# Will this change to a Trainium2 kernel pass its check?

The kernel runs 3 model parts in a row (gptneo, yuan, nllbd) on the 8 cores of one Trainium2 chip. It is written with Tile and Bass and kept as a source tree under src/, which a build step joins into one file. The check builds it, runs it in the instruction-level simulator with the race detector on, and compares the outputs with a reference. The source before the change passes.

## The change

~~~diff
--- a/src/common/arena.py
+++ b/src/common/arena.py
@@ -17,7 +17,7 @@
     (B, 65536, (("kt", [128, 32, 1024], BF16),)),
     (B, 2048, (("gb3", [6, 1024], BF16),)),
     (D, 24576, (("w_qkv", [128, 3, 8, 512], BF16),)),
-    (B + 2048, 38912, (
+    (B + 16384, 24576, (
         ("mem", [128, 3, 1024], BF16), ("memt", [128, 8, 384], BF16), ("w_ck", [128, 8, 128], BF16), ("w_cv", [128, 8, 128], BF16),
         ("gb_rows", [32, 128], BF16), ("x_own", [128, 256], BF16),
     )),
--- a/src/gptneo/finish.py
+++ b/src/gptneo/finish.py
@@ -2,7 +2,7 @@
 from src.common.names import ACT, BF16, OP
 def emit(k):
     at, sem = k.at, k.sem
-    acc = k.bank[4][:, 0:256]
+    acc = k.bank[0][:, 0:256]
     k.pe.wait_ge(sem["x_own"], 16)
     k.pe.matmul(acc, at["perm"][:, :], at["x_own"][:, :], start=True, stop=False)
     k.pe.matmul(acc, at["ones"][:, :], at["b_down"][:, :], start=False, stop=False)
@@ -20,13 +20,13 @@
     k.pe.wait_ge(sem["vec_dve"], 3)
     for i in range(2):
         k.pe.transpose(
-            k.bank16(5)[:, i * 128 : i * 128 + 128], at["y0"][:, i::2], at["ident"][:, :]
+            k.bank16(1)[:, i * 128 : i * 128 + 128], at["y0"][:, i::2], at["ident"][:, :]
         ).then_inc(sem["sum_pe"], 1)
     k.dve.wait_ge(sem["vec_dve"], 3)
     k.dve.wait_ge(sem["sum_pe"], 3)
     for i in range(2):
         k.dve.tensor_scalar(
-            at["msg0"][:, i * 64 : i * 64 + 64].bitcast(BF16), k.bank16(5)[:, i * 128 : i * 128 + 128],
+            at["msg0"][:, i * 64 : i * 64 + 64].bitcast(BF16), k.bank16(1)[:, i * 128 : i * 128 + 128],
             at["g_next32"][:, i : i + 1], None, op0=OP.mult,
         ).then_inc(sem["sum_dve"], 1)
     k.pool.wait_ge(sem["sum_act"], 1)
--- a/src/nllbd/config.py
+++ b/src/nllbd/config.py
@@ -1,5 +1,4 @@
-from src.gptneo.config import END_LOADS as MEM_LOADS
-from src.yuan.config import LAST_LOADS
+from src.yuan.config import LAST_LOADS, MEM_LOADS
 WIDTH, HEADS, DEPTH, MEMORY, HIDDEN = 1024, 2, 64, 384, 512
 COLS = WIDTH // 8
 EPS, SCALE, NEG = 1e-05, 0.125, -1e30
--- a/src/nllbd/memory.py
+++ b/src/nllbd/memory.py
@@ -6,6 +6,8 @@
     for i in range(config.MEM_LOADS, config.MEM_LOADS + 3):
         k.pe.wait_ge(sem[f"ring{i % RING}"], LOAD * (i // RING + 1))
     k.pe.wait_ge(sem["vec_dve"], vectors.DONE)
+    k.pe.wait_ge(sem["kt_act"], 4)
+    k.pe.wait_ge(sem["kt_dve"], 4)
     for a in range(3):
         if a == 2:
             k.pe.wait_ge(sem["mem_act"], 1)
--- a/src/schedule.py
+++ b/src/schedule.py
@@ -15,11 +15,10 @@
 def gptneo_layer(k):
     stream.batch(k, "rows", load.rows(k), k.act)
     stream.batch(k, "small", load.small(k), k.act)
-    stream.feed(k, 0, load.up(k) + load.down(k) + nllbd_load.memory(k))
-    stream.feed(k, yuan.W_LOADS, yuan_load.projections(k), ahead=2)
     keys_values = yuan_load.keys(k) + yuan_load.values(k)
-    stream.feed(k, yuan.KEY_LOADS, keys_values[:8], ahead=2)
-    stream.feed(k, yuan.KEY_LOADS + 8, keys_values[8:] + nllbd_load.attention(k))
+    stream.feed(k, 0, load.up(k) + load.down(k))
+    stream.feed(k, yuan.KEY_LOADS[0], keys_values[:4] + nllbd_load.memory(k) + yuan_load.projections(k), ahead=2)
+    stream.feed(k, yuan.KEY_LOADS[4], keys_values[4:] + nllbd_load.attention(k))
     consts.make(k)
     k.act.wait_ge(k.sem["boot"], consts.BOOT)
     consts.table(k, ACT.Gelu_apprx_tanh)
@@ -33,7 +32,11 @@
     down.emit(k)
     vectors.emit(k)
     nllbd_vectors.emit(k)
+    for n in range(4):
+        keys.emit(k, n)
     finish.emit(k)
+    for n in range(4, yuan.EARLY):
+        keys.emit(k, n)
     memory.emit(k)
 def yuan_layer(k):
     project.emit(k)
@@ -42,11 +45,11 @@
     consts.causal(k, nllbd.NEG)
     stream.batch(k, "w_o", yuan_load.w_o(k), k.pool)
     exchange.gather(k, k.at["y0_all"][:, :, :], k.at["y0"][:, :], "got_y0")
-    for n in range(34):
+    for n in range(yuan.EARLY, 34):
         if n < 32:
             keys.emit(k, n)
-        if n >= 2:
-            scores.emit(k, n - 2)
+        for m in range(min(2 * (n - yuan.EARLY), n - 2), min(2 * (n - yuan.EARLY) + 2, n - 1)):
+            scores.emit(k, m)
     soft.emit(k)
     values.emit(k)
     output.emit(k)
--- a/src/yuan/config.py
+++ b/src/yuan/config.py
@@ -2,11 +2,12 @@
 WIDTH, HEADS, DEPTH, PAST = 2048, 2, 128, 128
 COLS = WIDTH // 8
 EPS, SCALE = 1e-06, 0.088388348
-FIRST = END_LOADS + 3
-W_LOADS = FIRST
-KEY_LOADS = FIRST + 6
-VALUE_LOADS = FIRST + 22
-LAST_LOADS = FIRST + 38
+EARLY = 8
+MEM_LOADS = END_LOADS + 4
+W_LOADS = END_LOADS + 7
+KEY_LOADS = (*range(END_LOADS, END_LOADS + 4), *range(END_LOADS + 13, END_LOADS + 25))
+VALUE_LOADS = END_LOADS + 25
+LAST_LOADS = END_LOADS + 41
 EIGHT = ("core_a", "core_b", "hbm")
 SHARDS = {
     "yuan_g_a": (EIGHT,),
--- a/src/yuan/keys.py
+++ b/src/yuan/keys.py
@@ -2,9 +2,9 @@
 from src.common.names import ACT, LOAD, RING
 from src.yuan import config
 def emit(k, n):
-    at, sem, i, bank = k.at, k.sem, config.KEY_LOADS + n // 2, 4 + n % 4
+    at, sem, i, bank = k.at, k.sem, config.KEY_LOADS[n // 2], 4 + n % 4
     k.pe.wait_ge(sem[f"ring{i % RING}"], LOAD * (i // RING + 1))
-    if n == 2:
+    if n == 10:
         k.pe.wait_ge(sem["mem_act"], 3)
         k.pe.wait_ge(sem["mem_dve"], 2)
     if n >= 4:
--- a/src/yuan/vectors.py
+++ b/src/yuan/vectors.py
@@ -4,13 +4,13 @@
     at, sem = k.at, k.sem
     k.pe.wait_ge(sem["small"], 16 * SMALL)
     k.pe.wait_ge(sem["cos"], 48)
-    k.pe.wait_ge(sem["up_act"], 2)
-    vectors.spread(k, k.bank[5][:, 0:192], at["turns"][:, :])
+    k.pe.wait_ge(sem["down_act"], 2)
+    vectors.spread(k, k.bank[2][:, 0:192], at["turns"][:, :])
     for i in range(2):
-        mm = vectors.columns(k, k.bank[5][:, 192 + i : 193 + i], at["g_next"], 2, i)
+        mm = vectors.columns(k, k.bank[2][:, 192 + i : 193 + i], at["g_next"], 2, i)
     mm.then_inc(sem["vec_pe"], 1)
     k.dve.wait_ge(sem["vec_pe"], 1)
-    k.dve.tensor_copy(at["cos"][:, :], k.bank[5][:, 0:128]).then_inc(sem["vec_dve"], 1)
-    k.dve.tensor_copy(at["sin"][:, :], k.bank[5][:, 128:192]).then_inc(sem["vec_dve"], 1)
-    k.dve.tensor_copy(at["g_next32"][:, :], k.bank[5][:, 192:194]).then_inc(sem["vec_dve"], 1)
+    k.dve.tensor_copy(at["cos"][:, :], k.bank[2][:, 0:128]).then_inc(sem["vec_dve"], 1)
+    k.dve.tensor_copy(at["sin"][:, :], k.bank[2][:, 128:192]).then_inc(sem["vec_dve"], 1)
+    k.dve.tensor_copy(at["g_next32"][:, :], k.bank[2][:, 192:194]).then_inc(sem["vec_dve"], 1)
 
~~~

## Review

The change moves an arena block, reorders the ring loads, moves PSUM banks and starts eight key groups early. Which offsets and sizes does the arena give its blocks, and who shares the block that moves from B + 2048 to B + 16384?

~~~text
$ cat -n src/common/arena.py | sed -n '1,73p'
1	from math import prod
2	from src.common.names import BF16, F32
3	BASE, END = 16512, 229344
4	A = BASE
5	B = A + 65536
6	D = B + 65536
7	E = D + 24576
8	LANES = (
9	    (A, 65536, (("w_up", [128, 16, 1024], BF16), ("w_down", [128, 8, 2048], BF16))),
10	    (B + 40960, 24576, (
11	        ("x", [128, 2048], BF16), ("h", [128, 2048], BF16), ("ht", [128, 16, 128], BF16),
12	        ("hidt", [128, 8, 128], BF16), ("part", [128, 8, 256], BF16), ("parts", [128, 8, 256], BF16),
13	        ("b_up", [1, 1024], BF16),
14	    )),
15	    (B + 40960, 512, (("y0sq", [128, 256], BF16),)),
16	    (A, 65536, (("kv", [128, 32, 1024], BF16),)),
17	    (B, 65536, (("kt", [128, 32, 1024], BF16),)),
18	    (B, 2048, (("gb3", [6, 1024], BF16),)),
19	    (D, 24576, (("w_qkv", [128, 3, 8, 512], BF16),)),
20	    (B + 2048, 38912, (
21	        ("mem", [128, 3, 1024], BF16), ("memt", [128, 8, 384], BF16), ("w_ck", [128, 8, 128], BF16), ("w_cv", [128, 8, 128], BF16),
22	        ("gb_rows", [32, 128], BF16), ("x_own", [128, 256], BF16),
23	    )),
24	    (D, 24576, (("pick", [8, 8, 128], BF16), ("causal", [128, 128], BF16))),
25	    (B, 65536, (
26	        ("w_att", [128, 4, 8, 128], BF16), ("w_out", [128, 2, 8, 1024], BF16), ("w_up3", [128, 8, 512], BF16),
27	        ("w_down3", [128, 4, 1024], BF16),
28	    )),
29	    (A, 65536, (
30	        ("h3", [128, 1024], BF16), ("ht3", [128, 8, 128], BF16), ("stats3", [128, 2, 6], F32), ("mv3", [128, 2], F32),
31	        ("rstd3", [128, 1], F32), ("qkt", [128, 256], BF16), ("qct", [128, 128], BF16), ("v3", [128, 128], BF16),
32	        ("p3", [128, 2, 384], BF16), ("inv3", [128, 2, 128], BF16), ("pt3", [128, 2, 384], BF16), ("shift3", [128, 2], F32),
33	        ("tot3", [128, 2], F32), ("mixt3", [128, 128], BF16), ("mixtc", [128, 128], BF16), ("x2hi", [128, 1024], BF16), ("x2lo", [128, 1024], BF16),
34	        ("x3", [128, 1024], F32), ("hidt3", [128, 512], BF16), ("part3", [128, 8, 128], BF16), ("x3_own", [128, 128], F32),
35	        ("y2", [128, 128], BF16),
36	    )),
37	    (E, 8192, (*((f"turn{i}", [128, 256], F32) for i in (1, 2, 3, 4)),)),
38	    (E, 8192, (
39	        ("p0", [128, 128], F32), ("p1", [128, 128], F32), ("pn", [128, 256], BF16), ("pt", [128, 256], BF16),
40	        ("pd", [128, 8, 256], BF16),
41	    )),
42	    (E, 8192, (("y1_all", [128, 8, 256], BF16),)),
43	    (E + 8192, 16384, (("spread", [128, 8, 1024], BF16),)),
44	    (E + 8192, 16384, (
45	        ("mixes3", [128, 8, 128], BF16), ("mixesc", [128, 8, 128], BF16), ("parts3", [128, 8, 128], BF16),
46	        ("y2_all", [128, 8, 128], BF16),
47	    )),
48	    (E + 24576, END - E - 24576, (
49	        ("ident", [128, 128], BF16), ("perm", [128, 128], BF16), ("unperm", [128, 128], BF16), ("ones", [1, 128], BF16), ("mhalf", [128, 1], F32), ("spare", [128, 1], F32),
50	        ("gb", [128, 32], F32), ("b_down", [1, 256], BF16),
51	        ("g_next", [1, 256], BF16), ("turns", [1, 192], BF16), ("g_next32", [128, 2], F32), ("stats", [128, 4, 6], F32), ("mv", [128, 2], F32),
52	        ("rstd", [128, 1], F32), ("y0", [128, 256], BF16),
53	        ("msg0", [128, 129], F32), ("msgs0", [128, 8, 129], F32), ("y0_all", [128, 8, 256], BF16),
54	        ("w_o", [128, 16, 256], BF16), ("cos", [128, 128], F32), ("sin", [128, 64], F32),
55	        ("ms", [128, 1], F32), ("rs", [128, 1], F32), ("q16", [128, 256], BF16), ("v16", [128, 256], BF16),
56	        ("s_new", [128, 2], F32), ("p_new", [128, 2], F32), ("shift", [128, 2], F32), ("sum", [128, 2], F32), ("tot", [128, 2], F32),
57	        ("own8", [128, 8], F32), ("rsq", [128, 1], F32), ("diag0", [128, 128], BF16), ("diag1", [128, 128], BF16),
58	        ("mixt", [128, 256], BF16), ("mixes", [128, 8, 256], BF16), ("y1", [128, 256], BF16),
59	        ("gb3f", [128, 6, 8], F32), ("own3t", [128, 7], F32), ("up3t", [128, 4], F32),
60	        ("kct", [128, 384], BF16), ("vc", [128, 384], BF16), ("own3", [7, 128], BF16), ("wide3", [2, 1024], BF16), ("up3", [4, 128], BF16),
61	    )),
62	)
63	def spots():
64	    out = {}
65	    for base, room, tensors in LANES:
66	        at = base
67	        for name, shape, dtype in tensors:
68	            out[name] = (at, shape, dtype)
69	            at += -(-prod(shape[1:]) * (4 if dtype == F32 else 2) // 32) * 32
70	        assert at <= base + room, (tensors[0][0], at - base, room)
71	    return out
72	def place(nc, name, offset, shape, dtype):
73	    return nc.alloc_sbuf_tensor_at(name, shape, dtype, offset=offset)
~~~

The lanes put gb3 at B for 2048 bytes, kt over B to B + 65536, mem with its neighbours in the moved block, and x from B + 40960. How does keys.emit write kt, and where does its wait on mem_act and mem_dve stand?

~~~text
$ cat -n src/yuan/keys.py | sed -n '1,21p'
1	from src.common import pe
2	from src.common.names import ACT, LOAD, RING
3	from src.yuan import config
4	def emit(k, n):
5	    at, sem, i, bank = k.at, k.sem, config.KEY_LOADS + n // 2, 4 + n % 4
6	    k.pe.wait_ge(sem[f"ring{i % RING}"], LOAD * (i // RING + 1))
7	    if n == 2:
8	        k.pe.wait_ge(sem["mem_act"], 3)
9	        k.pe.wait_ge(sem["mem_dve"], 2)
10	    if n >= 4:
11	        k.pe.wait_ge(sem["kt_dve" if n % 2 else "kt_act"], n // 2 - 1)
12	    tiles = [at["kv"][:, n, r * 128 : r * 128 + 128] for r in range(8)]
13	    pe.transposes(k, bank, tiles).then_inc(sem["kt_pe"], 1)
14	    out = at["kt"][:, n, :].rearrange("p (c r s) -> p c r s", c=8, r=8)
15	    tile = k.bank16(bank).rearrange("p (r c s) -> p c r s", c=8, r=8)
16	    if n % 2:
17	        k.dve.wait_ge(sem["kt_pe"], n + 1)
18	        k.dve.tensor_copy(out, tile).then_inc(sem["kt_dve"], 1)
19	    else:
20	        k.act.wait_ge(sem["kt_pe"], n + 1)
21	        k.act.activation(out, tile, ACT.Copy).then_inc(sem["kt_act"], 1)
~~~

In which order does schedule.py emit feeds, layers, keys, scores and memory before the change?

~~~text
$ cat -n src/schedule.py | sed -n '1,80p'
1	from src.common import bias, consts, exchange, pe, stream
2	from src.common.names import ACT
3	from src.gptneo import down, finish, load, norm, up
4	from src.nllbd import attend, memory, merge, mlp, plan, project as nllbd_project
5	from src.nllbd import config as nllbd
6	from src.nllbd import finish as nllbd_finish
7	from src.nllbd import load as nllbd_load
8	from src.nllbd import norm as nllbd_norm
9	from src.nllbd import vectors as nllbd_vectors
10	from src.yuan import keys, output, project, rotate, scores, soft, values, vectors
11	from src.yuan import config as yuan
12	from src.yuan import load as yuan_load
13	def flat(k, name):
14	    return k.at[name][:, :, :].rearrange("p a c -> p (a c)")
15	def gptneo_layer(k):
16	    stream.batch(k, "rows", load.rows(k), k.act)
17	    stream.batch(k, "small", load.small(k), k.act)
18	    stream.feed(k, 0, load.up(k) + load.down(k) + nllbd_load.memory(k))
19	    stream.feed(k, yuan.W_LOADS, yuan_load.projections(k), ahead=2)
20	    keys_values = yuan_load.keys(k) + yuan_load.values(k)
21	    stream.feed(k, yuan.KEY_LOADS, keys_values[:8], ahead=2)
22	    stream.feed(k, yuan.KEY_LOADS + 8, keys_values[8:] + nllbd_load.attention(k))
23	    consts.make(k)
24	    k.act.wait_ge(k.sem["boot"], consts.BOOT)
25	    consts.table(k, ACT.Gelu_apprx_tanh)
26	    norm.emit(k)
27	    stream.batch(k, "cos", yuan_load.small(k), k.pool)
28	    stream.batch(k, "small3", nllbd_load.small(k), k.pool)
29	    load.own_columns(k)
30	    consts.later(k)
31	    up.emit(k)
32	    consts.table(k, ACT.Exp)
33	    down.emit(k)
34	    vectors.emit(k)
35	    nllbd_vectors.emit(k)
36	    finish.emit(k)
37	    memory.emit(k)
38	def yuan_layer(k):
39	    project.emit(k)
40	    rotate.emit(k)
41	    bias.make(k)
42	    consts.causal(k, nllbd.NEG)
43	    stream.batch(k, "w_o", yuan_load.w_o(k), k.pool)
44	    exchange.gather(k, k.at["y0_all"][:, :, :], k.at["y0"][:, :], "got_y0")
45	    for n in range(34):
46	        if n < 32:
47	            keys.emit(k, n)
48	        if n >= 2:
49	            scores.emit(k, n - 2)
50	    soft.emit(k)
51	    values.emit(k)
52	    output.emit(k)
53	def attention(k):
54	    at, sem = k.at, k.sem
55	    stream.feed(k, nllbd.O_LOADS[0], nllbd_load.wide(k))
56	    x = flat(k, "y1_all")[:, 0:1024]
57	    banks = [k.bank[4][:, :], k.bank[5][:, :]]
58	    k.pe.wait_ge(sem["causal"], 2)
59	    nllbd_norm.emit(k, 0, [x[:, 0:512], x[:, 512:1024]], [("got_y1", exchange.ALL)] * 2)
60	    nllbd_project.own(k)
61	    k.pe.wait_ge(sem["proj_act"], 2)
62	    k.pe.wait_ge(sem["proj_dve"], 1)
63	    attend.emit(
64	        k, 0, at["qkt"][:, 0:128], at["qkt"][:, 128:256], [at["v3"]], nllbd_vectors.own(k, "b_v"),
65	        at["mixt3"][:, :], at["mixes3"][:, :, :], "got_mix3",
66	    )
67	    merge.emit(k, 0, at["mixes3"], "got_mix3", [x])
68	    nllbd_norm.emit(k, 1, banks, [("merge_pe", 1), ("merge_pe", 2)])
69	    nllbd_project.cross(k)
70	    k.pe.wait_ge(sem["proj_act"], 3)
71	    vc = [at["vc"][:, j * 128 : j * 128 + 128] for j in range(3)]
72	    attend.emit(
73	        k, 1, at["qct"][:, :], at["kct"][:, :], vc, nllbd_vectors.own(k, "b_cv"), at["mixtc"][:, :], at["mixesc"][:, :, :],
74	        "got_mixc",
75	    )
76	    merge.split(k)
77	    k.dve.nop().then_inc(sem["att_done"], 1)
78	    k.pool.wait_ge(sem["sent"], 7 * exchange.SENT)
79	    k.pool.nop().then_inc(sem["att_sent"], 1)
80	    nllbd_load.arrived(k)
~~~

keys.emit transposes kv at A into kt at B through banks 4 to 7, and kv shares A with w_up and w_down. What does stream.feed wait for before a load, and what does ahead do?

~~~text
$ cat -n src/common/stream.py | sed -n '1,11p'
1	from src.common.names import LOAD, RING
2	def feed(k, first, loads, ahead=4):
3	    for i, (dst, src, gate) in enumerate(loads, first):
4	        if gate:
5	            k.sp.wait_ge(k.sem[gate[0]], gate[1])
6	        if i >= ahead:
7	            k.sp.wait_ge(k.sem[f"ring{(i - ahead) % RING}"], LOAD * ((i - ahead) // RING + 1))
8	        k.sp.dma_start(dst, src).then_inc(k.sem[f"ring{i % RING}"], LOAD)
9	def batch(k, sem, loads, engine):
10	    for dst, src in loads:
11	        engine.dma_start(dst, src).then_inc(k.sem[sem], 16)
~~~

The same order is needed on the producer side: which waits do the key, value and projection loads of yuan carry, and into which tiles do they write?

~~~text
$ cat -n src/yuan/load.py | sed -n '1,20p'
1	def blocks(past):
2	    return past[:, :, :, :].rearrange("(g f) h (p r) e -> (f h p) g (r e)", f=4, r=8)
3	def projections(k):
4	    out = []
5	    for c, n in enumerate("qkv"):
6	        src = k.ins[f"yuan_w_{n}"][:, :].rearrange("(r p i) n -> p r (i n)", p=128, i=2)
7	        out += [(k.at["w_qkv"][:, c, r : r + 4, :], src[:, r : r + 4, :], None) for r in (0, 4)]
8	    return out
9	def keys(k):
10	    past, gates = blocks(k.ins["yuan_k_past"]), {0: ("up_pe", 2), 16: ("down_pe", 4)}
11	    return [(k.at["kv"][:, n : n + 2, :], past[:, n : n + 2, :], gates.get(n)) for n in range(0, 32, 2)]
12	def values(k):
13	    past = blocks(k.ins["yuan_v_past"])
14	    return [(k.at["kv"][:, n : n + 2, :], past[:, n : n + 2, :], ("kt_pe", n + 2)) for n in range(0, 32, 2)]
15	def small(k):
16	    cos, sin = k.ins["yuan_cos"][0:1, :], k.ins["yuan_sin"][0:1, :]
17	    return [(k.at["turns"][:, 64 * i : 64 * i + 64], src) for i, src in enumerate((cos, cos, sin))]
18	def w_o(k):
19	    src = k.ins["yuan_w_o"][:, :].rearrange("(t p) n -> p t n", p=128)
20	    return [(k.at["w_o"][:, t : t + 4, :], src[:, t : t + 4, :]) for t in (0, 4, 8, 12)]
~~~

The memory loads move from ahead of the projections to behind four key loads. Which waits do the loads of nllbd memory and attention carry, and into which tiles do they write?

~~~text
$ cat -n src/nllbd/load.py | sed -n '1,31p'
1	from src.common.names import LOAD, RING
2	from src.nllbd import config
3	def small(k):
4	    vec = lambda n: k.ins[f"nllbd_{n}"][:]
5	    out = []
6	    for u, n in enumerate(config.NORMS):
7	        out += [(k.at["gb3"][2 * u + i : 2 * u + i + 1, :], vec(f"{c}_{n}").unsqueeze(0)) for i, c in enumerate("gb")]
8	    out += [(k.at["own3"][i : i + 1, :], vec(n).unsqueeze(0)) for i, n in enumerate(config.OWN)]
9	    out += [(k.at["wide3"][i : i + 1, :], vec(n).unsqueeze(0)) for i, n in enumerate(config.WIDE)]
10	    return out + [(k.at["up3"][:, :], vec("b_up").rearrange("(j n) -> j n", n=128))]
11	SMALL = 16
12	def tiles(k, n, t=8):
13	    return k.ins[f"nllbd_{n}"][:, :].rearrange("(p t) n -> p t n", t=t)
14	def memory(k):
15	    out = [(k.at["mem"][:, :, :], k.ins["nllbd_mem"][:, :].rearrange("(p a) c -> p a c", a=3), None)]
16	    return out + [(k.at[n][:, :, :], tiles(k, n), None) for n in ("w_ck", "w_cv")]
17	def attention(k):
18	    names = "w_q", "w_k", "w_v", "w_cq"
19	    return [(k.at["w_att"][:, i, :, :], tiles(k, n), ("sc_pe", 2)) for i, n in enumerate(names)]
20	def wide(k):
21	    out = []
22	    for u, n, gate in ((0, "w_o", None), (1, "w_co", ("got_mix3", 16))):
23	        src = k.ins[f"nllbd_{n}"][:, :].rearrange("(t p) n -> p t n", p=128)
24	        out += [(k.at["w_out"][:, u, t : t + 2, :], src[:, t : t + 2, :], gate) for t in (0, 2, 4, 6)]
25	    up, down = tiles(k, "w_up"), k.ins["nllbd_w_down"][:, :].rearrange("(t p) n -> p t n", p=128)
26	    out += [(k.at["w_up3"][:, t : t + 4, :], up[:, t : t + 4, :], None) for t in (0, 4)]
27	    return out + [(k.at["w_down3"][:, t : t + 2, :], down[:, t : t + 2, :], None) for t in (0, 2)]
28	def arrived(k):
29	    for i in range(config.O_LOADS[0], config.O_LOADS[0] + 12):
30	        k.sp.wait_ge(k.sem[f"ring{i % RING}"], LOAD * (i // RING + 1))
31	    k.sp.nop().then_inc(k.sem["att_loads"], 1)
~~~

key loads gate on up_pe 2 at n 0 and down_pe 4 at n 16, attention loads on sc_pe 2, and ahead bounds the loads in flight. Open hazards: banks 0, 1, 2 and 4 to 7, gb3 under kt[0], kv over w_up, mem under kt[8] onward. Which banks does down use and when are they read?

~~~text
$ cat -n src/gptneo/down.py | sed -n '1,27p'
1	from src.common import exchange
2	from src.common.names import ACT, LOAD, RING
3	from src.gptneo import config
4	def emit(k):
5	    at, sem = k.at, k.sem
6	    for j in range(8):
7	        i = config.DOWN_LOADS + j
8	        k.pe.wait_ge(sem[f"ring{i % RING}"], LOAD * (i // RING + 1))
9	        k.pe.wait_ge(sem["up_act"], 1 + j // 4)
10	        for n in range(4):
11	            mm = k.pe.matmul(
12	                k.bank[n][:, :], at["hidt"][:, j, :], at["w_down"][:, j, n * 512 : n * 512 + 512],
13	                start=j == 0, stop=j == 7,
14	            )
15	            if j == 7:
16	                mm.then_inc(sem["down_pe"], 1)
17	    for n in range(4):
18	        out = at["part"][:, 2 * n : 2 * n + 2, :].rearrange("p a c -> p (a c)")
19	        if n % 2 == 0:
20	            k.act.wait_ge(sem["down_pe"], n + 1)
21	            k.act.activation(out, k.bank[n][:, :], ACT.Copy).then_inc(sem["down_act"], 1)
22	        else:
23	            k.dve.wait_ge(sem["down_pe"], n + 1)
24	            k.dve.tensor_copy(out, k.bank[n][:, :]).then_inc(sem["down_dve"], 1)
25	    k.pool.wait_ge(sem["down_act"], 2)
26	    k.pool.wait_ge(sem["down_dve"], 2)
27	    exchange.scatter(k, at["parts"][:, :, :], at["part"][:, :, :], "got_parts")
~~~

The count up_pe of up gates the early key loads. Which banks does up use, where does up_pe rise, and which reads of w_up come before it?

~~~text
$ cat -n src/gptneo/up.py | sed -n '1,33p'
1	from src.common.names import ACT, LOAD, RING
2	from src.gptneo import config
3	from src.gptneo.load import SMALL
4	def emit(k):
5	    at, sem = k.at, k.sem
6	    for t in range(16):
7	        i = config.UP_LOADS + t // 2
8	        k.pe.wait_ge(sem[f"ring{i % RING}"], LOAD * (i // RING + 1))
9	        if t // 4 % 2 == 0:
10	            k.pe.wait_ge(sem["n1_act"], t // 8 * 4 + t % 4 + 1)
11	        else:
12	            k.pe.wait_ge(sem["n1_dve"], 12 + t // 8 * 4 + t % 4 + 1)
13	        for j in range(8):
14	            k.pe.matmul(
15	                k.bank[4 + j // 4][:, j % 4 * 128 : j % 4 * 128 + 128],
16	                at["w_up"][:, t, j * 128 : j * 128 + 128], at["ht"][:, t, :],
17	                start=t == 0 and j % 4 == 0, stop=False, skip_group_check=True,
18	            )
19	    k.pe.wait_ge(sem["small"], 16 * SMALL)
20	    for j in range(8):
21	        mm = k.pe.matmul(
22	            k.bank[4 + j // 4][:, j % 4 * 128 : j % 4 * 128 + 128],
23	            at["b_up"][:, j * 128 : j * 128 + 128], at["ones"][:, :],
24	            start=False, stop=j % 4 == 3, skip_group_check=True,
25	        )
26	        if j % 4 == 3:
27	            mm.then_inc(sem["up_pe"], 1)
28	    for half in range(2):
29	        k.act.wait_ge(sem["up_pe"], half + 1)
30	        k.act.activation(
31	            at["hidt"][:, 4 * half : 4 * half + 4, :], k.bank[4 + half][:, :].rearrange("p (j n) -> p j n", j=4),
32	            ACT.Gelu_apprx_tanh,
33	        ).then_inc(sem["up_act"], 1)
~~~

finish moves from banks 4 and 5 to 0 and 1 and now stands between keys 3 and 4. Which waits does finish hold before it writes bank 0, and which engines read its banks?

~~~text
$ cat -n src/gptneo/finish.py | sed -n '1,34p'
1	from src.common import exchange
2	from src.common.names import ACT, BF16, OP
3	def emit(k):
4	    at, sem = k.at, k.sem
5	    acc = k.bank[4][:, 0:256]
6	    k.pe.wait_ge(sem["x_own"], 16)
7	    k.pe.matmul(acc, at["perm"][:, :], at["x_own"][:, :], start=True, stop=False)
8	    k.pe.matmul(acc, at["ones"][:, :], at["b_down"][:, :], start=False, stop=False)
9	    k.pe.wait_ge(sem["got_parts"], exchange.ALL)
10	    for r in range(8):
11	        mm = k.pe.matmul(acc, at["perm"][:, :], at["parts"][:, r, :], start=False, stop=r == 7)
12	    mm.then_inc(sem["sum_pe"], 1)
13	    k.dve.wait_ge(sem["sum_pe"], 1)
14	    k.dve.tensor_copy(at["y0"][:, :], acc).then_inc(sem["sum_dve"], 1)
15	    k.act.wait_ge(sem["sum_dve"], 1)
16	    k.act.activation(
17	        at["y0sq"][:, :], at["y0"][:, :], ACT.Square, accum_out=at["msg0"][:, 128:129]
18	    ).then_inc(sem["sum_act"], 1)
19	    k.pe.wait_ge(sem["sum_dve"], 1)
20	    k.pe.wait_ge(sem["vec_dve"], 3)
21	    for i in range(2):
22	        k.pe.transpose(
23	            k.bank16(5)[:, i * 128 : i * 128 + 128], at["y0"][:, i::2], at["ident"][:, :]
24	        ).then_inc(sem["sum_pe"], 1)
25	    k.dve.wait_ge(sem["vec_dve"], 3)
26	    k.dve.wait_ge(sem["sum_pe"], 3)
27	    for i in range(2):
28	        k.dve.tensor_scalar(
29	            at["msg0"][:, i * 64 : i * 64 + 64].bitcast(BF16), k.bank16(5)[:, i * 128 : i * 128 + 128],
30	            at["g_next32"][:, i : i + 1], None, op0=OP.mult,
31	        ).then_inc(sem["sum_dve"], 1)
32	    k.pool.wait_ge(sem["sum_act"], 1)
33	    k.pool.wait_ge(sem["sum_dve"], 3)
34	    exchange.gather(k, at["msgs0"][:, :, :], at["msg0"][:, :], "got_y0t")
~~~

yuan vectors moves to bank 2 with a wait on down_act 2, and nllbd vectors follows. Which banks do the nllbd vectors use, who reads gb3, and what does DONE count?

~~~text
$ cat -n src/nllbd/vectors.py | sed -n '1,25p'
1	from src.common import vectors
2	from src.common.names import OP
3	from src.nllbd import config
4	from src.nllbd.load import SMALL
5	DONE = 8
6	def emit(k):
7	    at, sem, bank = k.at, k.sem, k.bank[3]
8	    k.pe.wait_ge(sem["small3"], 16 * SMALL)
9	    k.pe.wait_ge(sem["down_dve"], 2)
10	    for t in range(8):
11	        vectors.columns(k, bank[:, 6 * t : 6 * t + 6], at["gb3"], 8, t)
12	    vectors.columns(k, bank[:, 48:55], at["own3"], 1, 0)
13	    vectors.columns(k, bank[:, 56:60], at["up3"], 1, 0).then_inc(sem["vec_pe"], 1)
14	    k.dve.wait_ge(sem["vec_pe"], 2)
15	    k.dve.tensor_copy(at["gb3f"][:, :, :], bank[:, 0:48].rearrange("p (t u) -> p u t", u=6)).then_inc(sem["vec_dve"], 1)
16	    k.dve.tensor_copy(at["up3t"][:, :], bank[:, 56:60]).then_inc(sem["vec_dve"], 1)
17	    k.dve.tensor_copy(at["own3t"][:, :], bank[:, 48:55]).then_inc(sem["vec_dve"], 1)
18	    for n in ("b_q", "b_cq"):
19	        i = config.OWN.index(n)
20	        col = at["own3t"][:, i : i + 1]
21	        k.dve.wait_ge(sem["vec_dve"], 6)
22	        k.dve.tensor_scalar(col, col, config.SCALE, None, op0=OP.mult).then_inc(sem["vec_dve"], 1)
23	def own(k, name):
24	    i = config.OWN.index(name)
25	    return k.at["own3t"][:, i : i + 1]
~~~

memory gains waits on kt_act 4 and kt_dve 4. Which banks does memory write, who reads them, and when do mem_act and mem_dve rise?

~~~text
$ cat -n src/nllbd/memory.py | sed -n '1,32p'
1	from src.common import pe
2	from src.common.names import ACT, LOAD, RING
3	from src.nllbd import config, vectors
4	def emit(k):
5	    at, sem = k.at, k.sem
6	    for i in range(config.MEM_LOADS, config.MEM_LOADS + 3):
7	        k.pe.wait_ge(sem[f"ring{i % RING}"], LOAD * (i // RING + 1))
8	    k.pe.wait_ge(sem["vec_dve"], vectors.DONE)
9	    for a in range(3):
10	        if a == 2:
11	            k.pe.wait_ge(sem["mem_act"], 1)
12	        pe.transposes(k, 6 + a % 2, [at["mem"][:, a, t::8] for t in range(8)]).then_inc(sem["mem_pe"], 1)
13	        out = at["memt"][:, :, a * 128 : a * 128 + 128]
14	        tile = k.bank16(6 + a % 2).rearrange("p (t n) -> p t n", t=8)
15	        if a % 2:
16	            k.dve.wait_ge(sem["mem_pe"], a + 1)
17	            k.dve.tensor_copy(out, tile).then_inc(sem["mem_dve"], 1)
18	        else:
19	            k.act.wait_ge(sem["mem_pe"], a + 1)
20	            k.act.activation(out, tile, ACT.Copy).then_inc(sem["mem_act"], 1)
21	    k.pe.wait_ge(sem["mem_act"], 2)
22	    k.pe.wait_ge(sem["mem_dve"], 1)
23	    keys = k.bank[7][:, 0:384]
24	    pe.chain(k, keys, [(at["w_ck"][:, t, :], at["memt"][:, t, :]) for t in range(8)]).then_inc(sem["mem_pe"], 1)
25	    for a in range(3):
26	        pairs = [(at["memt"][:, t, a * 128 : a * 128 + 128], at["w_cv"][:, t, :]) for t in range(8)]
27	        mm = pe.chain(k, k.bank[6][:, a * 128 : a * 128 + 128], pairs)
28	    mm.then_inc(sem["mem_pe"], 1)
29	    k.act.wait_ge(sem["mem_pe"], 4)
30	    k.act.activation(at["kct"][:, :], keys, ACT.Identity, bias=vectors.own(k, "b_ck")).then_inc(sem["mem_act"], 1)
31	    k.dve.wait_ge(sem["mem_pe"], 5)
32	    k.dve.tensor_copy(at["vc"][:, :], k.bank[6][:, 0:384]).then_inc(sem["mem_dve"], 1)
~~~

After memory comes project, and key 8 follows rotate on the PE. Which banks does yuan project write, what does it wait for, and who reads bank 1?

~~~text
$ cat -n src/yuan/project.py | sed -n '1,30p'
1	from src.common import exchange
2	from src.common.names import ACT, BF16, LOAD, OP, RING
3	from src.yuan import config
4	BANKS = 3, 0, 1
5	def emit(k):
6	    at, sem = k.at, k.sem
7	    k.dve.wait_ge(sem["got_y0t"], exchange.ALL)
8	    k.dve.tensor_reduce(at["ms"][:, :], at["msgs0"][:, :, 128], axis=k.x_axis, op=OP.add).then_inc(sem["rms"], 1)
9	    k.dve.wait_ge(sem["rms"], 1)
10	    k.dve.tensor_scalar(
11	        at["ms"][:, :], at["ms"][:, :], 1.0 / config.WIDTH, config.EPS, op0=OP.mult, op1=OP.add
12	    ).then_inc(sem["rms"], 1)
13	    k.pool.wait_ge(sem["rms"], 2)
14	    k.pool.tensor_tensor(at["rs"][:, :], at["ms"][:, :], at["mhalf"][:, :], OP.pow).then_inc(sem["rms"], 1)
15	    k.dve.wait_ge(sem["rms"], 3)
16	    k.dve.tensor_scalar(at["rsq"][:, :], at["rs"][:, :], config.SCALE, None, op0=OP.mult).then_inc(sem["rms"], 1)
17	    k.pe.wait_ge(sem["got_y0t"], exchange.ALL)
18	    for t in range(16):
19	        xt = at["msgs0"][:, t // 2, t % 2 * 64 : t % 2 * 64 + 64].bitcast(BF16)
20	        for c in range(3):
21	            i = config.W_LOADS + 2 * c + t // 8
22	            if t % 8 == 0:
23	                k.pe.wait_ge(sem[f"ring{i % RING}"], LOAD * (i // RING + 1))
24	            w = at["w_qkv"][:, c, t // 2, t % 2 * 256 : t % 2 * 256 + 256]
25	            mm = k.pe.matmul(k.bank[BANKS[c]][:, 0:256], xt, w, start=t == 0, stop=t == 15)
26	            if t == 15:
27	                mm.then_inc(sem["qkv_pe"], 1)
28	    k.act.wait_ge(sem["rms"], 3)
29	    k.act.wait_ge(sem["qkv_pe"], 3)
30	    k.act.activation(at["v16"][:, :], k.bank[BANKS[2]][:, 0:256], ACT.Copy, scale=at["rs"][:, :]).then_inc(sem["qkv_act"], 1)
~~~

The up and down reads of banks 0 to 5 are awaited on the PE by up_act, down_act and down_dve. No hazard was found firing. Does the changed kernel pass?

## Verdict

1. The change loads four key blocks after down, transposes keys 0 to 7 around finish, moves mem to B + 16384, finish to banks 0 and 1, and yuan vectors to bank 2.
2. Memory: kt[0] to kt[7] end at B + 8 * 2048 = B + 16384, where mem starts. They cover gb3, whose PE reads precede key 0; kt_pe follows them. mem is read on the PE before key 8, memt before key 11, x_own in finish before key 16. kv[0:8] replaces w_up after up_pe 2; kv[16] still waits for down_pe 4.
3. Banks 4 and 5: down waits for up_act 2 before key 0. Banks 6 and 7: memory waits for kt_act 4 and kt_dve 4. Key 10 waits for mem_act 3 and mem_dve 2.
4. Banks 0 to 2: down_act 2 and down_dve 2 precede the new writes. The heaviest risk is bank 1, read by the DVE in finish and written by project. kt_dve 4 comes from key 7, behind that read on the DVE, so memory closes it.
5. Loads: counted from END_LOADS, 0 to 3, 4 to 6, 7 to 12, 13 to 24, 25 to 40, then 41, match the configs; ahead is at most 4. No load gate waits on later work. Scores take each m from 0 to 31 once, at most n - 2.
6. All come out closed.

Forecast: passes.

## The check

~~~text
tile_stack_gptneo_yuan_nllbd.py: 40 modules, 1109 lines
Relative error of output 0 in the simulator: 2.730e-03
Relative error of output 1 in the simulator: 3.980e-03
Relative error of output 2 in the simulator: 6.561e-03
1 passed
~~~

## What the pass rests on

The check passed. Two guards: the block of mem behind kt[7], and the new kt_act 4 and kt_dve 4 waits in memory, ahead of banks 6 and 7. Where does lib/concourse name the race detector's exception?

~~~text
$ grep -rnE 'RaceCondition|SemaphoreRace|race_detect|happens.before|vector clock' lib/concourse
(library or docs, not printed)
~~~

Where does docs describe how the race detector judges two accesses?

~~~text
$ grep -rnE '[Rr]ace' docs
(library or docs, not printed)
~~~

The greps pointed to lib/concourse/race_detector.pyi, lines 41 to 54 for the exceptions, and docs gave no rule in the lines shown. Which accesses do RaceCondition and PsumBankConflict cover there?

~~~text
$ cat -n lib/concourse/race_detector.pyi | sed -n '1,75p'
(library or docs, not printed)
~~~

race_detector.pyi makes PsumBankConflict a subclass of RaceCondition; one case in its docstring is a pair of engines, left without an order, that use the same PSUM bank in a common 32-partition quadrant, reads counted too, so order counts there. The memory waits on kt_act 4 and kt_dve 4 separate the PE from the ACT and DVE on banks 6 and 7. Does the check report a race in those banks once both waits are gone?

In memory.emit the waits on kt_act 4 and kt_dve 4 hold the PE until ACT has copied key 6 out of bank 6 and DVE key 7 out of bank 7. The ring waits and vec_dve 8 say nothing of these copies, and mem_act 1 is awaited after the first two groups. Without both waits the mem transposes write banks 6 and 7 behind key 7 on the PE while the copies may still read them, so the race detector should stop the run.

~~~diff
--- a/src/nllbd/memory.py
+++ b/src/nllbd/memory.py
@@ -6,8 +6,6 @@
     for i in range(config.MEM_LOADS, config.MEM_LOADS + 3):
         k.pe.wait_ge(sem[f"ring{i % RING}"], LOAD * (i // RING + 1))
     k.pe.wait_ge(sem["vec_dve"], vectors.DONE)
-    k.pe.wait_ge(sem["kt_act"], 4)
-    k.pe.wait_ge(sem["kt_dve"], 4)
     for a in range(3):
         if a == 2:
             k.pe.wait_ge(sem["mem_act"], 1)
~~~

A data race is likely: the race detector should raise RaceCondition or its subclass PsumBankConflict between the PE transposes of memory.py and the ACT or DVE copy of keys.py in bank 6 or bank 7.

~~~text
tile_stack_gptneo_yuan_nllbd.py: 40 modules, 1107 lines
E   concourse.bass_interp.WorkerRaceCondition: Worker process crashed during simulation: 2 (exit code 1), 3 (exit code 1), 4 (exit code 1), 5 (exit code 1), 6 (exit code 1), 7 (exit code 1), 8 (exit code 1)
E   Worker 2 raised bass_rust.PsumBankConflict: PSUM bank conflict (core 1): Activation READ(bank6) and the earlier PE WRITE(bank6) both use PSUM bank 6, partitions 0-31, and nothing orders them: the earlier instruction is PE instruction #281 and engine Activation is only synchronized with PE instructions through #266. Two engines may not access one 2048-byte PSUM bank within the same 32-partition quadrant at the same time, reads included and whether or not their bytes overlap (here partitions 0-127 on PE and 0-127 on Activation): the bank is one single-ported RAM per partition and the hardware does not arbitrate. On trn2 the NEFF runs to completion and NRT reports TRAINIUM_NC_ERROR_TYPE_PSUM_COLLISION (NRT_EXEC_COMPLETED_WITH_ERR, code 1004), a colliding read can return corrupted data and a colliding Activation or DVE write is mostly dropped; measured for every pairing of a PE write, an Activation read or write and a DVE read or write in one block, clean across quadrants and across banks. Order the two with a semaphore wait, or put them on different banks. (neuron-cc's scheduler fen
E   Prior Instruction I-843 :  PE Matmult out=[dt.bfloat16@bank6_set+768:[[1024, 128], [1, 128]]] in=[dt.bfloat16@timed_kernel/ident_157_set:[[128, 128], [1, 128]], dt.bfloat16@timed_kernel/mem_108_set+6:[[3072, 128], [8, 128]]] start_tensor_calc=True stop_tensor_calc=True is_transpose=True tile_size=(128, 128) tile_position=(0, 0)  layer=timed_kernel
E   Current Instruction I-820 : ACT Activation wait:S[kt_pe]>=7 out=[dt.bfloat16@timed_kernel/kt_105_set+6144:[[32768, 128], [1, 1024]]] in=[dt.bfloat16@bank6_set:[[1024, 128], [16, 8], [128, 8], [1, 16]], 0, 1, 0] func=ActivationFunctionType.Copy  update:S[kt_act]++1 layer=timed_kernel
E   Prior WRITE AP: PhysicalAccessPattern(ap=[[1024, 128], [1, 128]], offset=768, dtype=dt.bfloat16, dynamic_ap_info=None, memref='bank6', memsetref='bank6_set', shape_register=None, bass_ap=None)
E   Current READ AP: PhysicalAccessPattern(ap=[[1024, 128], [16, 8], [128, 8], [1, 16]], offset=0, dtype=dt.bfloat16, dynamic_ap_info=None, memref='bank6', memsetref='bank6_set', shape_register=None, bass_ap=None)
E   Prior Instruction Traceback:
E     File "test_sim_stack_gptneo_yuan_nllbd.py", line 1161, in test_tile_stack_gptneo_yuan_nllbd
E       _rtest()
E     File "test_sim_stack_gptneo_yuan_nllbd.py", line 867, in test_tile_stack_gptneo_yuan_nllbd
E       _ret = tile_stack_gptneo_yuan_nllbd_kernel(tc, ins, outs)
E     File "src/main.py:13, in tile_stack_gptneo_yuan_nllbd_kernel
E       schedule__run(k)
E     File "src/schedule.py:101, in schedule__run
E       schedule__gptneo_layer(k)
E     File "src/schedule.py:40, in schedule__gptneo_layer
E       nllbd_memory__emit(k)
E     File "src/nllbd/memory.py:12, in nllbd_memory__emit
E       common_pe__transposes(k, 6 + a % 2, [at["mem"][:, a, t::8] for t in range(8)]).then_inc(sem["mem_pe"], 1)
E     File "src/common/pe.py:7, in common_pe__transposes
E       mm = k.pe.transpose(k.bank16(bank)[:, n * 128 : n * 128 + 128], tile, k.at["ident"][:, :])
E   Current Instruction Traceback:
E     File "test_sim_stack_gptneo_yuan_nllbd.py", line 1161, in test_tile_stack_gptneo_yuan_nllbd
E       _rtest()
E     File "test_sim_stack_gptneo_yuan_nllbd.py", line 867, in test_tile_stack_gptneo_yuan_nllbd
E       _ret = tile_stack_gptneo_yuan_nllbd_kernel(tc, ins, outs)
E     File "src/main.py:13, in tile_stack_gptneo_yuan_nllbd_kernel
E       schedule__run(k)
E     File "src/schedule.py:101, in schedule__run
E       schedule__gptneo_layer(k)
E     File "src/schedule.py:39, in schedule__gptneo_layer
E       yuan_keys__emit(k, n)
E     File "src/yuan/keys.py:21, in yuan_keys__emit
E       k.act.activation(out, tile, common_names__ACT.Copy).then_inc(sem["kt_act"], 1)
E   (The other workers' errors are in this exception's `raised`, and on stderr.)
1 failed
~~~

## Why

With the change, src/schedule.py puts keys 0 to 7 ahead of memory.emit; keys 2, 3, 6 and 7 use banks 6 and 7, which memory.emit then writes. In src/nllbd/memory.py the PE first waits for kt_act 4 and kt_dve 4, raised by the copies of keys 6 and 7 out of these banks. The changed kernel passed; with both waits removed, PsumBankConflict named the Activation read of bank6 for key 6 and an earlier PE write from memory.py, with nothing ordering them. That report does not test kt_dve and bank 7 separately, and the runs do not isolate the moved mem block, the wait at key 10, or the new banks of finish and yuan vectors.

In both passing versions, the PE waited for ACT and DVE counts from the earlier stage's copies before memory and keys reused each other's banks 6 and 7; without memory's two waits, the changed kernel failed.

Read before the verdict: src/common/arena.py:1-73, src/yuan/keys.py:1-21, src/schedule.py:1-80, src/common/stream.py:1-11, src/yuan/load.py:1-20, src/nllbd/load.py:1-31, src/gptneo/down.py:1-27, src/gptneo/up.py:1-33, src/gptneo/finish.py:1-34, src/nllbd/vectors.py:1-25, src/nllbd/memory.py:1-32, src/yuan/project.py:1-30.
